# Will this change to a Trainium2 kernel pass its check?

The kernel runs 3 model parts in a row (electra, cnx2, lstm) on the 8 cores of one Trainium2 chip. It is written with Tile and Bass and kept as a source tree under src/, which a build step joins into one file. The check builds it, runs it in the instruction-level simulator with the race detector on, and compares the outputs with a reference. The source before the change passes.

## The change

~~~diff
--- a/src/cnx2/layer.py
+++ b/src/cnx2/layer.py
@@ -1,11 +1,13 @@
 from src.cnx2 import conv, ffn, finish, prepare, response
 from src.common.exchange import Mail
 from src.common.pe import spin
-def run(env, s, loads):
+def run(env, s, loads, work):
     h_mail, y_mail = ([Mail(env, f"c_{n}{h}", renew=h == 1) for h in range(2)] for n in "hy")
     z_mail = Mail(env, "c_z", renew=True)
-    def load(mail):
-        env.stream.issue(s, loads.pop(0), gate=(mail.sent, mail.sent.n))
+    def pause(i, mail):
+        env.stream.issue(s, loads[i], gate=(mail.sent, mail.sent.n))
+        if i in work:
+            work[i](((1, 0), (1, 1), (0, 1)))
     s.meet(env.nc.scalar, env.nc.vector)
     for b in range(2):
         conv.norm(env, s, conv.conv(env, s, b, lambda k: k % 4 if b == 0 else k))
@@ -16,13 +18,13 @@
         prepare.fold_up(env, s, b)
         if b == 0:
             prepare.diagonals(env, s, 1, 0, 3)
-        load(h_mail[1])
+        pause(3 * b, h_mail[1])
         spin(env, s, (1, 0), 3)
         s.need(env.nc.tensor, f"c_wup{b}")
         spin(env, s, (1, 0), 2)
         ffn.up(env, s, b)
         response.share(env, s, b, z_mail)
-        load(z_mail)
+        pause(3 * b + 1, z_mail)
         spin(env, s, (3, 0), 2)
         s.need(env.nc.tensor, "c_gs")
         spin(env, s, (3, 0), 2)
@@ -30,7 +32,7 @@
             prepare.diagonals(env, s, 1, 3, 5)
         response.scale(env, s)
         ffn.down(env, s, b, y_mail)
-        load(y_mail[1])
+        pause(3 * b + 2, y_mail[1])
         if b == 0:
             prepare.diagonals(env, s, 1, 5, 7)
         spin(env, s, (3, 1), 3)
--- a/src/lstm/layer.py
+++ b/src/lstm/layer.py
@@ -4,7 +4,7 @@
 from src.common.pe import spin
 from src.electra import leave
 from src.lstm import prepare, rows
-from src.lstm.config import SLOTS, STEPS, TILES
+from src.lstm.config import STEPS, TILES
 from src.lstm.post import Post
 from src.lstm.recur import Recurrence
 Act = mybir.ActivationFunctionType
@@ -18,7 +18,7 @@
 RESIDUAL = {1: 0, 2: 1, 7: 2, 9: 3}
 STORES = {6: "e_y0all", 7: "l_y1r"}
 QUARTERS = {2: 1, 3: 1, 4: 1, 5: 1}
-SPINS = {0: 2, 1: 2, 3: 1, 4: 1, 5: 4, 7: 1}
+SPINS = {0: 4, 1: 3, 2: 4, 3: 1, 7: 2, 9: 2}
 def run(env, s, loads):
     mails = {n: Mail(env, f"l_{n}") for n in ("x0", "x1", "p0", "p1", "p2", "p3", "o0", "o1", "o2", "o3")}
     posts = [Post(env, s, g, steps, mails[f"x{g % 2}"], mails[f"p{g}"], mails[f"o{g}"], g == 3) for g, steps in enumerate(TILES)]
@@ -48,14 +48,14 @@
 def step(env, s, rec, posts, i, y0):
     nc = env.nc
     if i == 0:
-        env.stream.hold(nc.tensor, "l_bin", "l_win", "l_wback")
-        s.need(nc.tensor, "l_start")
+        env.stream.hold(nc.tensor, "l_bin", "l_wback")
+        s.need(nc.tensor, "l_start", "l_win")
         rec.bias(0)
         rec.gates_h(0, stop=False)
         s.need(nc.tensor, "y1t_first0")
-        rec.gates_x(0, (0, 1, 2, 6, 7, 8))
+        rec.gates_x(0, range(0, 3))
         s.need(nc.tensor, "y1t_first1")
-        rec.ready = s.pe(rec.gates_x(0, (3, 4, 5, 9, 10, 11), stop=True))
+        rec.ready = s.pe(rec.gates_x(0, range(3, 6), stop=True))
         s.need(nc.tensor, "y1t")
     else:
         rec.gates_h(i)
@@ -65,25 +65,23 @@
     rec.cell(i)
     if i + 1 < STEPS:
         rec.bias(i + 1)
-        rec.gates_x(i + 1, range(0, 5))
+        rec.gates_x(i + 1)
     else:
         stage(posts, "1.turn")
         spin(env, s, (0, 0), 1)
     rec.share(i)
     for _ in range(QUARTERS.get(i, 0)):
         y0.quarter(s)
-    if i + 1 < STEPS:
-        rec.gates_x(i + 1, range(5, SLOTS))
-    if i == 0:
+    if i == 1:
         prepare.mlp_columns(env, s)
-    if i == 1:
+    if i == 3:
         prepare.mlp_bias(env, s)
     for name in PLAN.get(i, []):
         stage(posts, name)
-    if i in (1, 2):
-        prepare.mlp_gain(env, s, range(6) if i == 1 else range(6, 12))
-    if i in (2, 3):
-        prepare.mlp_sums(env, s, range(6) if i == 2 else range(6, 12), (3, 0))
+    if i in (3, 4):
+        prepare.mlp_gain(env, s, range(6) if i == 3 else range(6, 12))
+    if i in (4, 5):
+        prepare.mlp_sums(env, s, range(6) if i == 4 else range(6, 12), (3, 0))
     if i in SPINS:
         spin(env, s, (1, 0), SPINS[i])
     if i < 3:
--- a/src/lstm/prepare.py
+++ b/src/lstm/prepare.py
@@ -2,7 +2,8 @@
 from concourse.alu_op_type import AluOpType as Op
 from src.common import columns, fold
 from src.common.arena import BF16
-from src.lstm.config import BATCH, MID, SLOTS, V, weight_slot
+from src.cnx2.config import PAD
+from src.lstm.config import BATCH, MID, SLOTS, UNITS, V, XK, weight_slot
 Act = mybir.ActivationFunctionType
 def initial_rows(env, s):
     nc, a = env.nc, env.arena
@@ -26,6 +27,23 @@
     s.note("l_start", (s.dve, last))
     s.done(s.pe, m, "l_h0p")
     s.done(s.dve, last, "l_c0")
+def join(env, s, g, banks):
+    nc, a, w = env.nc, env.arena, env.arena["l_win"]
+    env.stream.hold(nc.tensor, "l_win", first=2 * g + 2)
+    for c, bank in enumerate(banks):
+        ps = s.take(bank)[:, PAD:PAD + 2 * UNITS].rearrange("p (k u) -> p k u", k=2)
+        for h in range(2):
+            mm = nc.tensor.matmul(ps, lhsT=a["ident"][:], rhs=w[:, XK * h + 2 * c:XK * h + 2 * c + 2, g, :], start=h == 0, stop=h == 1)
+        m, out = s.pe(mm), w[:, 2 * c:2 * c + 2, g, :]
+        if c == 1:
+            s.pe.hold(nc.scalar, m)
+            s.give(bank, s.act, s.act(nc.scalar.activation(out, ps, Act.Copy)))
+        else:
+            s.pe.hold(nc.vector, m)
+            s.give(bank, s.dve, s.dve(nc.vector.tensor_copy(out=out, in_=ps)))
+    s.note("l_win", (s.dve, s.dve.n), (s.act, s.act.n))
+    s.done(s.dve, s.dve.n, "l_win")
+    s.done(s.act, s.act.n, "l_win")
 def mlp_columns(env, s):
     nc, a = env.nc, env.arena
     env.stream.hold(nc.vector, "l_stage")
--- a/src/lstm/recur.py
+++ b/src/lstm/recur.py
@@ -22,9 +22,9 @@
         a = self.env.arena
         self.s.take((0, i % 2))
         return self.gates(i, lambda c: a["ones"][0:1, 0:BATCH], lambda c: a["l_bin"][:], [0], start=True)
-    def gates_x(self, i, slots, stop=False):
+    def gates_x(self, i, slots=range(XK), stop=False):
         a = self.env.arena
-        return self.gates(i, lambda c: a["y1t"][:, c % XK, BATCH * i:BATCH * i + BATCH], lambda c: a["l_win"][:, c, :, :], slots, stop=stop)
+        return self.gates(i, lambda c: a["y1t"][:, c, BATCH * i:BATCH * i + BATCH], lambda c: a["l_win"][:, c, :, :], slots, stop=stop)
     def gates_h(self, i, stop=True):
         a, nc = self.env.arena, self.env.nc
         if i in self.arrived:
--- a/src/schedule.py
+++ b/src/schedule.py
@@ -8,6 +8,7 @@
 from src.electra import loads as eloads
 from src.lstm import layer as lstm
 from src.lstm import loads as lloads
+from src.lstm import prepare as lprepare
 from src.lstm import rows as lrows
 def start(env, s):
     nc, groups = env.nc, env.stream.issue_groups
@@ -30,11 +31,11 @@
         wo, up, md = mlp[0:8], mlp[8:16], mlp[16:22]
         electra.run(env, s, cloads.small(env, 0) + w_in[0:1],
                     lambda: w0[0:1] + thin("sp", 0, 18) + lloads.initial(env),
-                    lambda i: ((lloads.state(env), cloads.small(env, 1)), (thin("pool", 18, 28),))[i])
-        pauses = [w0[1:] + thin("sp", 28, 32), w1[0:1] + w_in[1:3] + up[0:2], w1[1:] + w_in[3:5], w_in[5:7] + up[2:3],
-                  w_in[7:8] + up[3:8] + lloads.mlp_small(env), []]
-        cnx2.run(env, s, pauses)
-        posts = lstm.run(env, s, [wo[0:4], wo[4:8], md[0:2], md[2:4], md[4:6]])
+                    lambda i: ((lloads.state(env), cloads.small(env, 1)), ())[i])
+        pauses = [w0[1:] + thin("sp", 18, 21), w1[0:1] + w_in[1:3] + thin("sp", 21, 23), w1[1:] + w_in[3:5] + thin("sp", 23, 25),
+                  w_in[5:7] + thin("sp", 25, 28), w_in[7:8] + thin("sp", 28, 32) + wo + lloads.mlp_small(env), []]
+        cnx2.run(env, s, pauses, {p: lambda banks, g=g: lprepare.join(env, s, g, banks) for g, p in enumerate((2, 3, 4, 5))})
+        posts = lstm.run(env, s, [up[0:3], up[3:6], up[6:8], md[0:2], md[2:4], md[4:6]])
         banks = [b[:] for b in env.arena.banks]
         for line in (s.pe, s.act, s.dve):
             s.done(line, line.n, *banks)
~~~

## Review

The diff moves projection work into a new join that folds pairs of l_win slots in place, and it renumbers LSTM load groups and stages. This look reads src/lstm/layer.py, changed by the diff, from the top. Which loads does the LSTM issue at each step, and what does PLAN place between the steps?

~~~text
$ cat -n src/lstm/layer.py | sed -n '1,80p'
1	from concourse import mybir
2	from src.common import tables
3	from src.common.exchange import Mail
4	from src.common.pe import spin
5	from src.electra import leave
6	from src.lstm import prepare, rows
7	from src.lstm.config import SLOTS, STEPS, TILES
8	from src.lstm.post import Post
9	from src.lstm.recur import Recurrence
10	Act = mybir.ActivationFunctionType
11	PLAN = {
12	    4: ["0.project"], 5: ["0.flip", "0.share_x"], 6: ["0.scale", "0.up"], 7: ["0.turn", "0.down0"], 8: ["0.down12", "0.share_parts", "1.project"],
13	    9: ["1.flip", "1.share_x", "0.total"], 10: ["0.share_out", "1.scale", "1.up"], 11: ["2.project", "1.down0"],
14	}
15	TAIL = ["3.project", "2.flip", "2.share_x", "3.flip", "3.share_x", "sqrt", "1.down12", "x 1.share_parts", "2.scale", "2.up", "3.scale", "3.up_a",
16	        "2.turn", "3.up_b", "2.down", "2.share_parts", "3.turn", "3.down", "3.share_parts", "1.total", "1.share_out", "2.total", "2.share_out",
17	        "3.total", "3.share_out"]
18	RESIDUAL = {1: 0, 2: 1, 7: 2, 9: 3}
19	STORES = {6: "e_y0all", 7: "l_y1r"}
20	QUARTERS = {2: 1, 3: 1, 4: 1, 5: 1}
21	SPINS = {0: 2, 1: 2, 3: 1, 4: 1, 5: 4, 7: 1}
22	def run(env, s, loads):
23	    mails = {n: Mail(env, f"l_{n}") for n in ("x0", "x1", "p0", "p1", "p2", "p3", "o0", "o1", "o2", "o3")}
24	    posts = [Post(env, s, g, steps, mails[f"x{g % 2}"], mails[f"p{g}"], mails[f"o{g}"], g == 3) for g, steps in enumerate(TILES)]
25	    rec, y0 = Recurrence(env, s), leave.Share(env)
26	    tables.warm(env, s, Act.Sigmoid)
27	    rows.gather(env, s)
28	    for i in range(STEPS):
29	        step(env, s, rec, posts, i, y0)
30	        env.stream.issue(s, loads[i] if i < len(loads) else [], gate=(s.dve, rec.copied))
31	        if i in STORES:
32	            s.done(s.dve, rec.copied, STORES[i])
33	    rec.close()
34	    for name in TAIL:
35	        if name == "sqrt":
36	            tables.warm(env, s, Act.Sqrt)
37	            continue
38	        if name == "3.project":
39	            rec.mails[(STEPS - 1) % 2].arrived.hold(env.nc.tensor, rec.arrived[STEPS])
40	        if name.startswith("x "):
41	            s.need(env.nc.gpsimd, "x3")
42	        stage(posts, name.removeprefix("x "))
43	    s.settle(env.nc.scalar, *(p.o_mail.arrived for p in posts), y0.mail.arrived)
44	    return posts
45	def stage(posts, name):
46	    g, what = name.split(".")
47	    getattr(posts[int(g)], what)()
48	def step(env, s, rec, posts, i, y0):
49	    nc = env.nc
50	    if i == 0:
51	        env.stream.hold(nc.tensor, "l_bin", "l_win", "l_wback")
52	        s.need(nc.tensor, "l_start")
53	        rec.bias(0)
54	        rec.gates_h(0, stop=False)
55	        s.need(nc.tensor, "y1t_first0")
56	        rec.gates_x(0, (0, 1, 2, 6, 7, 8))
57	        s.need(nc.tensor, "y1t_first1")
58	        rec.ready = s.pe(rec.gates_x(0, (3, 4, 5, 9, 10, 11), stop=True))
59	        s.need(nc.tensor, "y1t")
60	    else:
61	        rec.gates_h(i)
62	        for e in (nc.vector, nc.gpsimd):
63	            rec.mails[(i - 1) % 2].arrived.hold(e, rec.arrived[i])
64	        next(p for p in posts if i - 1 in p.steps).keep(i - 1)
65	    rec.cell(i)
66	    if i + 1 < STEPS:
67	        rec.bias(i + 1)
68	        rec.gates_x(i + 1, range(0, 5))
69	    else:
70	        stage(posts, "1.turn")
71	        spin(env, s, (0, 0), 1)
72	    rec.share(i)
73	    for _ in range(QUARTERS.get(i, 0)):
74	        y0.quarter(s)
75	    if i + 1 < STEPS:
76	        rec.gates_x(i + 1, range(5, SLOTS))
77	    if i == 0:
78	        prepare.mlp_columns(env, s)
79	    if i == 1:
80	        prepare.mlp_bias(env, s)
~~~

Line 28-32 issue loads[i] after step i gated on rec.copied, and PLAN starts with 0.project at step 4. The diff replaces stream.issue arguments and adds hold with first=2*g+2. This look follows env.stream from lines 30 and 51. How do issue and hold count a tile, and what does first mean?

~~~text
$ cat -n src/common/stream.py | sed -n '1,80p'
1	RING = 16
2	LOADED = 16
3	class Load:
4	    def __init__(self, name, dst, src):
5	        self.name, self.dst, self.src = name, dst, src
6	class Stream:
7	    def __init__(self, env):
8	        self.env, self.at, self.own, self.here = env, 0, 0, {}
9	        self.ring = [env.tc.alloc_semaphore(f"load{i}") for i in range(RING)]
10	    def issue(self, s, loads, gate=None):
11	        eng = self.env.nc.sync
12	        if gate and loads:
13	            gate[0].hold(eng, gate[1])
14	        for load in loads:
15	            slot, turn = self.at % RING, self.at // RING
16	            self.at += 1
17	            if turn:
18	                eng.wait_ge(self.ring[slot], LOADED * turn)
19	            self.start(s, eng, load, self.ring[slot], LOADED * (turn + 1))
20	    def issue_groups(self, s, eng, *groups):
21	        for group in groups:
22	            self.own += 1
23	            sem = self.env.tc.alloc_semaphore(f"own{self.own}")
24	            for load in group:
25	                self.start(s, eng, load, sem, LOADED * len(group))
26	    def start(self, s, eng, load, sem, count):
27	        eng.dma_start(out=load.dst, in_=load.src).then_inc(sem, LOADED)
28	        self.here.setdefault(load.name, []).append((sem, count))
29	        s.done_at.setdefault((sem, count), []).append(self.env.arena[load.name][:])
30	    def ends(self):
31	        last = {}
32	        for marks in self.here.values():
33	            for sem, count in marks:
34	                last[sem.num] = (sem, max(count, last.get(sem.num, (sem, 0))[1]))
35	        return list(last.values())
36	    def hold(self, engine, *names, first=None):
37	        for name in names:
38	            last = {sem.num: (sem, count) for sem, count in self.here[name][:first]}
39	            for sem, count in last.values():
40	                engine.wait_ge(sem, count)
~~~

Stream.py shows each ring load waits for the prior turn of its slot, and hold takes the marks of a name in issue order, cut off at first where it is given (line 38). hold(first=2g+2) depends on what w_in holds and where it is issued. This look reads src/schedule.py, changed by the diff. What are w_in, up, md, wo and thin, and which runs first?

~~~text
$ cat -n src/schedule.py | sed -n '1,60p'
1	from src.cnx2 import layer as cnx2
2	from src.cnx2 import loads as cloads
3	from src.common import columns, constants, exchange
4	from src.common.lines import section
5	from src.common.map import place
6	from src.electra import layer as electra
7	from src.electra import leave
8	from src.electra import loads as eloads
9	from src.lstm import layer as lstm
10	from src.lstm import loads as lloads
11	from src.lstm import rows as lrows
12	def start(env, s):
13	    nc, groups = env.nc, env.stream.issue_groups
14	    x, small = eloads.first(env)
15	    env.stream.issue(s, x)
16	    env.read_core_index("sp")
17	    groups(s, nc.scalar, small[0:2], small[2:3], small[3:])
18	    constants.build(env, s, 3072)
19	    exchange.hello(env, s)
20	    env.read_core_index("pool")
21	    groups(s, nc.gpsimd, eloads.residual(env), eloads.rows(env), columns.loads(env, "e_stage", eloads.vectors(env)))
22	def run(env):
23	    place(env.arena)
24	    constants.identity(env)
25	    with section(env, "main") as s:
26	        start(env, s)
27	        thin = lambda queue, a, b: lloads.w_back(env, queue)[a:b]
28	        w0, w1 = (cloads.weights(env, b) for b in range(2))
29	        w_in, mlp = lloads.w_in(env), lloads.mlp(env)
30	        wo, up, md = mlp[0:8], mlp[8:16], mlp[16:22]
31	        electra.run(env, s, cloads.small(env, 0) + w_in[0:1],
32	                    lambda: w0[0:1] + thin("sp", 0, 18) + lloads.initial(env),
33	                    lambda i: ((lloads.state(env), cloads.small(env, 1)), (thin("pool", 18, 28),))[i])
34	        pauses = [w0[1:] + thin("sp", 28, 32), w1[0:1] + w_in[1:3] + up[0:2], w1[1:] + w_in[3:5], w_in[5:7] + up[2:3],
35	                  w_in[7:8] + up[3:8] + lloads.mlp_small(env), []]
36	        cnx2.run(env, s, pauses)
37	        posts = lstm.run(env, s, [wo[0:4], wo[4:8], md[0:2], md[2:4], md[4:6]])
38	        banks = [b[:] for b in env.arena.banks]
39	        for line in (s.pe, s.act, s.dve):
40	            s.done(line, line.n, *banks)
41	    leave.store(env)
42	    lrows.store(env)
43	    for p in posts:
44	        p.store()
~~~

Besides schedule.py, the order and size of the l_win loads decide what hold(first=2g+2) covers. The diff names l_win, l_stage, PAD, XK, SLOTS, UNITS and weight_slot. This look greps them over src. Where are l_win, its neighbours and its constants declared, and who reads each?

~~~text
$ grep -rnE 'l_win|l_wup|l_wo|l_wdown|l_md|l_stage|\bXK\b|\bSLOTS\b|\bPAD\b|weight_slot|UNITS =' src
src/cnx2/config.py:10:PAD = HALO
src/cnx2/conv.py:3:from src.cnx2.config import CH, HK, KT, OWN, PAD, TAPS
src/cnx2/conv.py:13:        ps = s.take((0, h))[:, PAD:PAD + HALF]
src/cnx2/conv.py:24:    us = [a.banks[0][:, h, PAD:PAD + HALF].rearrange("p (k t) -> p k t", k=HK) for h in range(2)]
src/cnx2/conv.py:31:    total = s.take((2, 1))[:, PAD:PAD + OWN]
src/cnx2/conv.py:42:    squares = s.take((2, 0))[:, PAD:PAD + OWN]
src/cnx2/ffn.py:3:from src.cnx2.config import COL, HK, KT, MT, OWN, PAD, POS, WIN
src/cnx2/ffn.py:13:    ps = [s.take(bank)[:, PAD:PAD + POS] for bank in UP]
src/cnx2/ffn.py:46:        nc.tensor.matmul(ps[k][:, PAD:PAD + POS], lhsT=w[:, 0, 128 * k:128 * k + 128], rhs=a["c_hid"][:, 0, :], start=True, stop=False)
src/cnx2/ffn.py:53:            mm = nc.tensor.matmul(ps[k][:, PAD:PAD + POS], lhsT=w[:, m, 128 * k:128 * k + 128], rhs=a["c_hid"][:, m, :], start=False, stop=m == 2)
src/lstm/recur.py:5:from src.lstm.config import BATCH, CT, SLOTS, STEPS, V, XK, weight_slot
src/lstm/recur.py:27:        return self.gates(i, lambda c: a["y1t"][:, c % XK, BATCH * i:BATCH * i + BATCH], lambda c: a["l_win"][:, c, :, :], slots, stop=stop)
src/lstm/recur.py:32:        mm = self.gates(i, lambda c: a["l_hT"][:, i, BATCH * c:BATCH * c + BATCH], lambda c: a["l_wback"][:, weight_slot(c), :, :], range(SLOTS), stop=stop)
src/lstm/recur.py:72:        s.done(s.pe, s.pe.n, "l_hT", "l_wback", "l_win", "y1t", "l_bin", "ones", "l_t", "l_o")
src/lstm/config.py:3:SLOTS = 12
src/lstm/config.py:4:XK = 6
src/lstm/config.py:9:def weight_slot(c):
src/lstm/layer.py:7:from src.lstm.config import SLOTS, STEPS, TILES
src/lstm/layer.py:51:        env.stream.hold(nc.tensor, "l_bin", "l_win", "l_wback")
src/lstm/layer.py:76:        rec.gates_x(i + 1, range(5, SLOTS))
src/lstm/plan.py:2:from src.lstm.config import BATCH, H, MID, ROWS, SLOTS, STEPS, UNITS, V
src/lstm/plan.py:3:RECUR = [("l_win", (128, SLOTS, 4, UNITS), BF16), ("l_wback", (128, SLOTS, 4, UNITS), BF16)]
src/lstm/plan.py:4:MLP = [("l_wmup", (128, SLOTS, MID), BF16), ("l_wmdown", (128, 3, H), BF16), ("l_wo", (128, SLOTS, UNITS), BF16)]
src/lstm/plan.py:6:    ("l_bin", (1, 4, UNITS), BF16), ("l_bo", (1, UNITS), BF16), ("l_bmd", (1, UNITS), BF16), ("l_stage", (27, 128), BF16),
src/lstm/plan.py:10:    ("l_h0", (BATCH, H), BF16), ("l_h0p", (BATCH, H), BF16), ("l_c0", (128, V), BF16), ("l_hT", (128, STEPS + 1, SLOTS * BATCH), BF16),
src/lstm/plan.py:15:    ("l_staged", (27, 128), BF16), ("l_y1r", (128, 3, 768), BF16), ("l_tr", (128, SLOTS, ROWS), BF16), ("l_X", (128, 2, SLOTS, ROWS), BF16), ("l_z", (128, 2, MID), BF16), ("l_sums", (128, MID), F32), ("l_zf", (128, MID), F32),
src/lstm/prepare.py:5:from src.lstm.config import BATCH, MID, SLOTS, V, weight_slot
src/lstm/prepare.py:10:    h0 = a["l_h0p"][:].rearrange("b (s c) -> b s c", s=SLOTS)
src/lstm/prepare.py:16:    h0, ps = a["l_h0p"][:].rearrange("b (s c) -> b s c", s=SLOTS), s.take(bank).bitcast(BF16)
src/lstm/prepare.py:18:    for c in range(SLOTS):
src/lstm/prepare.py:19:        mm = nc.tensor.transpose(ps[:, BATCH * c:BATCH * c + BATCH], h0[:, weight_slot(c), :], a["ident"][0:BATCH, 0:BATCH])
src/lstm/prepare.py:22:    m2 = s.dve(nc.vector.tensor_copy(out=a["l_hT"][:, 0, :], in_=ps[:, 0:SLOTS * BATCH]))
src/lstm/prepare.py:31:    env.stream.hold(nc.vector, "l_stage")
src/lstm/prepare.py:32:    out, src = a["l_staged"], a["l_stage"]
src/lstm/prepare.py:35:    m = s.dve(nc.vector.tensor_copy(out=out[0:2 * SLOTS, :].rearrange("n (q r) -> n q r", r=8), in_=src[0:2 * SLOTS, :].rearrange("n (r q) -> n q r", r=8)))
src/lstm/prepare.py:37:    s.done(s.dve, m, "l_stage")
src/lstm/prepare.py:38:    columns.turn(env, s, "l_staged", 27, (3, 1), "l_col", "l_colb")
src/lstm/prepare.py:43:    m = fold.bias(env, s, a["l_wmup"], SLOTS, 3, colb[:, 12:24], col[:, 24:27], a["l_bmup"][:], (3, 1))
src/lstm/prepare.py:60:        mm = nc.tensor.matmul(ps, lhsT=a["ones"][:], rhs=a["l_wmup"][:, k, :], start=k == 0, stop=k == SLOTS - 1)
src/lstm/prepare.py:61:    if ks[-1] == SLOTS - 1:
(59 lines in all)
~~~

Schedule.py: joins run at pauses 2 to 5, after the w_in groups; l_win is declared with shape (128, SLOTS=12, 4, UNITS) in plan.py:3. Pool thin 18 to 28 moves to the sync ring and up goes to the LSTM. This look reads src/lstm/loads.py from the calls at schedule.py:29. Which bytes do w_in[k], w_back, mlp loads and mlp_small cover, and how many loads are there?

~~~text
$ cat -n src/lstm/loads.py | sed -n '1,70p'
1	from concourse import bass
2	from src.common.stream import Load
3	from src.lstm.config import BATCH, CT, SLOTS, UNITS, V
4	def state(env):
5	    a, ins, u0 = env.arena, env.ins, env.pid["pool"] * UNITS
6	    return [Load("l_h0", a["l_h0"][:], ins["lstm_h0"]),
7	            *[Load("l_c0", a["l_c0"][BATCH * j:BATCH * j + BATCH, :], ins["lstm_c0"][:, bass.ds(u0 + V * j, V)]) for j in range(CT)]]
8	def initial(env):
9	    a, ins = env.arena, env.ins
10	    b_in = ins["lstm_b_in"].rearrange("(g u) -> g u", g=4)[:, bass.ds(env.pid["sp"] * UNITS, UNITS)]
11	    return [Load("l_bin", a["l_bin"][:], b_in.unsqueeze(0)), *[Load(f"l_{k}", a[f"l_{k}"][:], ins[f"lstm_{n}"].unsqueeze(0)) for k, n in (("bo", "b_o"), ("bmd", "b_mdown"))]]
12	def w_in(env):
13	    src = env.ins["lstm_w_in"].rearrange("(k p) (g u) -> p k g u", p=128, g=4)[:, :, :, bass.ds(env.pid["sp"] * UNITS, UNITS)]
14	    return [Load("l_win", env.arena["l_win"][:, 6 * h:6 * h + 6, g, :], src[:, 6 * h:6 * h + 6, g, :]) for g in range(4) for h in range(2)]
15	def w_back(env, queue="sp"):
16	    src = env.ins["lstm_w_back"].rearrange("(r s q) (g u) -> r g q s u", r=8, s=SLOTS, q=16, g=4)[:, :, :, :, bass.ds(env.pid[queue] * UNITS, UNITS)]
17	    return [Load("l_wback", env.arena["l_wback"][r:128:8, :, g, :], src[r, g]) for g in range(4) for r in range(8)]
18	def mlp_small(env):
19	    a, ins = env.arena, env.ins
20	    out = [Load("l_stage", a["l_stage"][SLOTS * i:SLOTS * i + SLOTS, :].rearrange("n (r q) -> n r q", r=8), ins[f"lstm_{n}"].rearrange("(r n q) -> n r q", r=8, n=SLOTS))
21	           for i, n in enumerate(("g_m", "b_m"))]
22	    out.append(Load("l_stage", a["l_stage"][2 * SLOTS:2 * SLOTS + 3, :], ins["lstm_b_mup"].rearrange("(n c) -> n c", c=128)))
23	    return out
24	def mlp(env):
25	    a, ins = env.arena, env.ins
26	    wo = ins["lstm_w_o"].rearrange("(r s q) c -> r q s c", r=8, s=SLOTS, q=16)
27	    out = [Load("l_wo", a["l_wo"][r:128:8, :, :], wo[r]) for r in range(8)]
28	    up = ins["lstm_w_mup"].rearrange("(r s q) c -> r q s c", r=8, s=SLOTS, q=16)
29	    out += [Load("l_wmup", a["l_wmup"][r:128:8, :, :], up[r]) for r in range(8)]
30	    down = ins["lstm_w_mdown"].rearrange("(m p) c -> p m c", p=128)
31	    return out + [Load("l_wmdown", a["l_wmdown"][:, :, 256 * n:256 * n + 256], down[:, :, 256 * n:256 * n + 256]) for n in range(6)]
~~~

Loads.py:12-14 gives w_in eight loads, two per g, so the hold of 2*g+2 covers group g, and all eight are issued by pause 4. Open: bank (3,0) now spans steps 4 and 5 around PLAN stages; l_wo is loaded at pause 4. From schedule.py:23, this look reads src/common/map.py. Where do l_wo, l_wback and l_win lie, and beside which tiles?

~~~text
$ cat -n src/common/map.py | sed -n '1,60p'
1	from src.cnx2 import plan as cnx2
2	from src.common import constants
3	from src.common.arena import TOTAL, nbytes
4	from src.electra import plan as electra
5	from src.lstm import plan as lstm
6	def place(a):
7	    small = a.stack(0, constants.PLAN + cnx2.CONSTS + cnx2.SHARED + lstm.CONSTS)
8	    weights = a.stack(small, electra.WEIGHTS)
9	    assert a.stack(small, lstm.MLP + lstm.POST_ROWS) <= weights
10	    kept = a.stack(weights, electra.KEPT + cnx2.MAIL + cnx2.KEPT)
11	    state = a.stack(kept, lstm.STATE)
12	    a.stack(kept + nbytes(*lstm.STATE[0][1:]), lstm.LAST)
13	    a.stack(kept + sum(nbytes(*t[1:]) for t in lstm.STATE[0:3]) + 1024, electra.ROWS)
14	    bridge = a.stack(state, electra.CONSTS + electra.BRIDGE)
15	    work = max(a.stack(bridge, electra.FRONT), a.stack(bridge, electra.BACK), a.stack(state, cnx2.WORK))
16	    cweights = a.stack(work, cnx2.WEIGHTS)
17	    assert a.stack(work, lstm.POST) <= cweights
18	    end = a.stack(cweights, lstm.RECUR + lstm.STORED)
19	    assert end <= TOTAL
~~~

The diff shifts mlp_bias, mlp_gain and mlp_sums to steps 3 to 5 and puts join in this file. This look reads src/lstm/prepare.py around those hunks. Which loads does each of them hold for, and when is bank (3,0) taken and given back?

~~~text
$ cat -n src/lstm/prepare.py | sed -n '7,75p'
7	def initial_rows(env, s):
8	    nc, a = env.nc, env.arena
9	    env.stream.hold(nc.gpsimd, "l_h0")
10	    h0 = a["l_h0p"][:].rearrange("b (s c) -> b s c", s=SLOTS)
11	    m = s.pool(nc.gpsimd.tensor_copy(out=h0.rearrange("b s (q r) -> b s q r", r=8), in_=a["l_h0"][:].rearrange("b (r s q) -> b s q r", r=8, q=16)))
12	    s.note("l_h0p", (s.pool, m))
13	    s.done(s.pool, m, "l_h0", "l_h0p")
14	def initial(env, s, bank):
15	    nc, a = env.nc, env.arena
16	    h0, ps = a["l_h0p"][:].rearrange("b (s c) -> b s c", s=SLOTS), s.take(bank).bitcast(BF16)
17	    s.need(nc.tensor, "l_h0p")
18	    for c in range(SLOTS):
19	        mm = nc.tensor.transpose(ps[:, BATCH * c:BATCH * c + BATCH], h0[:, weight_slot(c), :], a["ident"][0:BATCH, 0:BATCH])
20	    m = s.pe(mm)
21	    s.pe.hold(nc.vector, m)
22	    m2 = s.dve(nc.vector.tensor_copy(out=a["l_hT"][:, 0, :], in_=ps[:, 0:SLOTS * BATCH]))
23	    s.give(bank, s.dve, m2)
24	    env.stream.hold(nc.vector, "l_c0")
25	    last = s.dve(nc.vector.tensor_copy(out=a["l_gc"][:, V:2 * V], in_=a["l_c0"][:]))
26	    s.note("l_start", (s.dve, last))
27	    s.done(s.pe, m, "l_h0p")
28	    s.done(s.dve, last, "l_c0")
29	def mlp_columns(env, s):
30	    nc, a = env.nc, env.arena
31	    env.stream.hold(nc.vector, "l_stage")
32	    out, src = a["l_staged"], a["l_stage"]
33	    s.dve(nc.vector.tensor_copy(out=out[:], in_=src[:]))
34	    s.dve.hold(nc.vector, s.dve.n)
35	    m = s.dve(nc.vector.tensor_copy(out=out[0:2 * SLOTS, :].rearrange("n (q r) -> n q r", r=8), in_=src[0:2 * SLOTS, :].rearrange("n (r q) -> n q r", r=8)))
36	    s.dve.hold(nc.tensor, m)
37	    s.done(s.dve, m, "l_stage")
38	    columns.turn(env, s, "l_staged", 27, (3, 1), "l_col", "l_colb")
39	def mlp_bias(env, s):
40	    nc, a, col, colb = env.nc, env.arena, env.arena["l_col"], env.arena["l_colb"]
41	    env.stream.hold(nc.tensor, "l_wmup")
42	    s.need(nc.tensor, "l_colb")
43	    m = fold.bias(env, s, a["l_wmup"], SLOTS, 3, colb[:, 12:24], col[:, 24:27], a["l_bmup"][:], (3, 1))
44	    s.note("l_bmup", (s.dve, m), (s.pe, s.pe.n))
45	    s.done(s.pe, s.pe.n, "l_colb")
46	def mlp_gain(env, s, ks):
47	    a = env.arena
48	    s.need(env.nc.scalar, "l_bmup", "l_colb")
49	    for k in ks:
50	        w = a["l_wmup"][:, k, :]
51	        m = s.act(env.nc.scalar.activation(w, w, Act.Copy, scale=a["l_col"][:, k:k + 1]))
52	    for name in ("l_wmup", f"l_wmup_{ks[0]}"):
53	        s.note(name, (s.act, m))
54	    s.done(s.act, m, "l_wmup", "l_col")
55	def mlp_sums(env, s, ks, bank):
56	    nc, a = env.nc, env.arena
57	    ps = (s.take(bank) if ks[0] == 0 else a.banks[bank[0]][:, bank[1], :])[:, 0:MID]
58	    s.need(nc.tensor, f"l_wmup_{ks[0]}")
59	    for k in ks:
60	        mm = nc.tensor.matmul(ps, lhsT=a["ones"][:], rhs=a["l_wmup"][:, k, :], start=k == 0, stop=k == SLOTS - 1)
61	    if ks[-1] == SLOTS - 1:
62	        s.pe.hold(nc.vector, s.pe(mm))
63	        m = s.dve(nc.vector.tensor_scalar(out=a["l_sums"][:], in0=ps, scalar1=-1.0, scalar2=None, op0=Op.mult))
64	        s.give(bank, s.dve, m)
65	        s.note("l_sums", (s.dve, m))
66	        s.done(s.pe, s.pe.n, "ones", "l_wmup")
67	        s.done(s.dve, m, "l_sums")
~~~

PLAN at layer.py:12 puts 0.flip and 0.share_x in step 5 and the diff puts the halves of mlp_sums on (3,0) in steps 4 and 5. This look reads src/lstm/post.py, from layer.py:8. Which banks do project, flip and up take, and is (3,0) among them?

~~~text
$ cat -n src/lstm/post.py | sed -n '1,80p'
1	from concourse import bass, mybir
2	from concourse.alu_op_type import AluOpType as Op
3	from src.common import norm
4	from src.common.pe import transpose
5	from src.lstm.config import BATCH, EPS, MID, SLOTS, UNITS, weight_slot
6	Act = mybir.ActivationFunctionType
7	HALF = UNITS // 2
8	RINGS = {"project": (3, 1), "flip": (2, 0), "up": (3, 0), "turn": (2, 1), "down": ((3, 0), (2, 0), (2, 1)), "total": (3, 1)}
9	LAST = {"project": (0, 0), "flip": (0, 1), "up": (1, 0), "turn": (1, 1), "down": ((0, 0), (0, 1), (1, 0)), "total": (1, 1)}
10	class Post:
11	    def __init__(self, env, s, g, steps, x_mail, p_mail, o_mail, last):
12	        self.env, self.s, self.g, self.a, self.nc, self.steps, self.last = env, s, g, env.arena, env.nc, steps, last
13	        self.r, self.ring, self.banks = BATCH * len(steps), g % 2, LAST if last else RINGS
14	        self.x_mail, self.p_mail, self.o_mail = x_mail, p_mail, o_mail
15	    def note(self, key, *marks):
16	        self.s.note(f"{key}{self.g}", *marks)
17	    def need(self, engine, *keys):
18	        self.s.need(engine, *(f"{key}{self.g}" for key in keys))
19	    def before(self, key, engine, n=1):
20	        if self.g >= n:
21	            self.s.need(engine, f"{key}{self.g - n}")
22	    def residual(self):
23	        a, g, r, row = self.a, self.g, self.r, BATCH * self.steps[0]
24	        rows = slice(row % 128, row % 128 + r)
25	        src = a["l_y1r"][rows, row // 128, bass.ds(self.env.pid["pool"] % 4 * UNITS, UNITS)]
26	        self.s.need(self.nc.gpsimd, f"l_y1r{row // 128}")
27	        self.before("xo_made", self.nc.gpsimd, 2)
28	        if rows.start:
29	            self.s.pool.hold(self.nc.gpsimd, self.s.pool.n)
30	        self.note("xres", (self.s.pool, self.s.pool(self.nc.gpsimd.tensor_copy(out=a["l_xres"][0:r, self.ring, :], in_=src))))
31	        if rows.start:
32	            self.s.pool.hold(self.nc.gpsimd, self.s.pool.n)
33	        self.s.done(self.s.pool, self.s.pool.n, "l_xres")
34	    def bias(self, ps, name):
35	        a = self.a
36	        self.env.stream.hold(self.nc.tensor, name)
37	        self.nc.tensor.matmul(ps, lhsT=a["ones"][0:1, 0:self.r], rhs=a[name][:], start=True, stop=False)
38	    def keep(self, step):
39	        a, s, k = self.a, self.s, BATCH * self.steps.index(step)
40	        if self.r == BATCH:
41	            return
42	        if k == 0:
43	            self.before("kept_read", self.nc.vector)
44	        m = s.dve(self.nc.vector.tensor_copy(out=a["l_tr"][:, :, k:k + BATCH], in_=a["l_hT"][:, step + 1, :].rearrange("p (c b) -> p c b", b=BATCH)))
45	        self.note("kept", (s.dve, m))
46	        s.done(s.dve, m, "l_tr", "l_hT")
47	    def project(self):
48	        a, nc, s, g, r = self.a, self.nc, self.s, self.g, self.r
49	        ps, xo = s.take(self.banks["project"])[0:r, 0:UNITS], a["l_xo"][0:r, g, :]
50	        if r == BATCH:
51	            h = lambda c: a["l_hT"][:, self.steps[0] + 1, BATCH * c:BATCH * c + BATCH]
52	        else:
53	            self.need(nc.tensor, "kept")
54	            h = lambda c: a["l_tr"][:, c, 0:r]
55	        self.env.stream.hold(nc.tensor, "l_wo")
56	        self.bias(ps, "l_bo")
57	        for c in range(SLOTS):
58	            mm = nc.tensor.matmul(ps, lhsT=h(c), rhs=a["l_wo"][:, weight_slot(c), :], start=False, stop=c == SLOTS - 1)
59	        m = s.pe(mm)
60	        self.note("kept_read", (s.pe, m))
61	        s.pe.hold(nc.vector, m)
62	        self.need(nc.vector, "xres")
63	        self.before("flipped", nc.vector, 2)
64	        self.before("x_sent", nc.vector, 2)
65	        x = [s.dve(nc.vector.tensor_tensor(out=out, in0=ps, in1=a["l_xres"][0:r, self.ring, :], op=Op.add)) for out in (a["l_xs"][0:r, self.ring, :], xo)]
66	        s.give(self.banks["project"], s.dve, x[1])
67	        self.note("xs", (s.dve, x[0]))
68	        self.note("xo_made", (s.dve, x[1]))
69	        s.dve.hold(nc.vector, x[1])
70	        st = s.dve(nc.vector.bn_stats(out=a["l_st"][0:r, self.ring, :], in_=xo))
71	        self.note("st", (s.dve, st))
72	        s.done(s.pe, m, "l_hT", "l_tr", "l_wo", "l_bo", "ones")
73	        s.done(s.dve, st, "l_xres", "l_xo", "l_st", "l_xs")
74	    def flip(self):
75	        a, nc, s, r, n = self.a, self.nc, self.s, self.r, 2 if self.r > BATCH else 4
76	        ps, xs, w = s.take(self.banks["flip"]), a["l_xs"][0:r, self.ring, :], UNITS // n
77	        self.need(nc.tensor, "xs")
78	        for h in range(n):
79	            mm = transpose(self.env, ps[0:w, r * h:r * h + r], xs[:, w * h:w * h + w], a["ident"][0:r, 0:r])
80	        m = s.pe(mm)
~~~

Map.py:8-9,18 sets l_win and l_wback above cnx2 weights and l_wo over electra.WEIGHTS; post.py:8 gives project (3,1) and flip (2,0), so those two miss (3,0). Open: the join banks from the diff, reached through PAD, in cnx2. Where are (1,0), (1,1), (0,1) taken and given, and is any zero margin kept in them?

~~~text
$ grep -rnE 'take\(|give\(|banks\b|UP\b|DOWN\b|HALO|HALF =|^(HALF|POS|OWN|WIN|PAD|HK|COL)\b|memset|memzero' src/cnx2
src/cnx2/config.py:1:POS, CH, HID = 384, 768, 3072
src/cnx2/config.py:2:OWN, HALO = 48, 3
src/cnx2/config.py:3:WIN = OWN + 2 * HALO
src/cnx2/config.py:7:COL = {"taps": 0, "g": 42, "b": 48, "ls": 54, "b_down": 60, "b_up": 66, "grn": 69}
src/cnx2/config.py:9:HK = KT // 2
src/cnx2/config.py:10:PAD = HALO
src/cnx2/response.py:21:    bank, den, sc, hid = s.take((3, 1)), a["c_den"], a["c_scale"], a["c_hid"]
src/cnx2/response.py:30:    s.give((3, 1), dve, m)
src/cnx2/conv.py:8:HALF = HK * OWN
src/cnx2/conv.py:13:        ps = s.take((0, h))[:, PAD:PAD + HALF]
src/cnx2/conv.py:24:    us = [a.banks[0][:, h, PAD:PAD + HALF].rearrange("p (k t) -> p k t", k=HK) for h in range(2)]
src/cnx2/conv.py:31:    total = s.take((2, 1))[:, PAD:PAD + OWN]
src/cnx2/conv.py:40:    s.give((2, 1), dve, m)
src/cnx2/conv.py:42:    squares = s.take((2, 0))[:, PAD:PAD + OWN]
src/cnx2/conv.py:46:        s.give((0, h), dve, m)
src/cnx2/conv.py:55:    s.give((2, 0), act, m)
src/cnx2/finish.py:2:from src.cnx2.config import HALO, HK, OWN, WIN
src/cnx2/finish.py:15:    pool(nc.gpsimd.tensor_scalar(out=x[:, :, 0:HALO], in0=x[:, :, 0:HALO], scalar1=a["edge"][:, 0:1], scalar2=None, op0=Op.mult))
src/cnx2/finish.py:16:    s.note("c_x'", (pool, pool(nc.gpsimd.tensor_scalar(out=x[:, :, WIN - HALO:], in0=x[:, :, WIN - HALO:], scalar1=a["edge"][:, 1:2], scalar2=None, op0=Op.mult))))
src/cnx2/finish.py:23:        bank = s.take((3, h))
src/cnx2/finish.py:32:            marks.append(dve(nc.vector.tensor_tensor(out=y, in0=ps[:, :, HALO:HALO + OWN], in1=xs[:, :, HALO:HALO + OWN], op=Op.add)))
src/cnx2/finish.py:33:            s.give((3, h), dve, marks[h])
src/cnx2/finish.py:42:        s.give((3, h), dve, m)
src/cnx2/ffn.py:7:UP = ((3, 0), (3, 1), (0, 0))
src/cnx2/ffn.py:12:        zero(env, s.take((k // 2, k % 2)))
src/cnx2/ffn.py:13:    ps = [s.take(bank)[:, PAD:PAD + POS] for bank in UP]
src/cnx2/ffn.py:31:        s.give(UP[m], act, g)
src/cnx2/ffn.py:41:    ps = [s.take((k // 2, k % 2)) for k in range(KT)]
src/cnx2/ffn.py:63:        s.give((k // 2, k % 2), *evac[k])
~~~

The cnx2 lines show UP=(3,0),(3,1),(0,0) at ffn.py:7, all (k//2,k%2) at ffn.py:41, conv on (0,h), and zero at ffn.py:12. No join bank is in UP. Open from map.py:8-9: which tiles of electra.WEIGHTS or lists above them overlie l_wo?

~~~text
$ grep -rnE '^[A-Z_]+ = \[|^ +\("[a-z]_|^def (nbytes|stack)|^[A-Z, ]+ = [0-9]|e_y0all' src
src/electra/config.py:1:ROWS, D, HEADS, E, FF = 640, 512, 8, 64, 2048
src/electra/config.py:2:CORES = 8
src/electra/config.py:7:EPS = 1e-5
src/electra/plan.py:3:WEIGHTS = [
src/electra/plan.py:4:    ("e_wqk", (128, 4, 128), BF16), ("e_wv", (128, 4, 64), BF16), ("e_wo", (128, HEADS, D), BF16),
src/electra/plan.py:5:    ("e_wup", (128, 4, 2048), BF16), ("e_wdown", (128, 16, D), BF16),
src/electra/plan.py:6:    ("e_brow", (128, 2048), BF16),
src/electra/plan.py:8:CONSTS = [
src/electra/plan.py:9:    ("e_bqk", (128, 1), BF16), ("e_bqk32", (128, 1), F32), ("e_bv", (64, 1), BF16), ("e_bv32", (64, 1), F32),
src/electra/plan.py:10:    ("e_vec", (KEEP, 3, D), BF16),
src/electra/plan.py:11:    ("e_res", (KEEP, D), BF16), ("e_stage", (16, 128), BF16), ("col_a", (128, 16), F32),
src/electra/plan.py:13:BRIDGE = [
src/electra/plan.py:14:    ("e_mixT", (64, 648), BF16), ("e_mixR", (128, HEADS, KEEP), BF16), ("e_x1", (KEEP, D), F32), ("e_bias", (KEEP, D), F32), ("e_mv", (KEEP, 8), F32),
src/electra/plan.py:16:FRONT = [
src/electra/plan.py:17:    ("e_x", (128, 5, D), BF16), ("e_xT", (128, 4, 640), BF16), ("e_qT", (128, 640), BF16), ("e_kT", (128, 640), BF16),
src/electra/plan.py:18:    ("e_v", (128, 5, E), BF16), ("e_p", (128, 2, 640), BF16), ("e_pT", (128, 2, 5, 128), BF16), ("e_max", (128, 8), F32), ("e_sum", (128, 8), F32),
src/electra/plan.py:20:BACK = [
src/electra/plan.py:21:    ("e_t", (KEEP, D), F32), ("e_stats", (KEEP, 24), F32), ("e_nx", (KEEP, D), BF16),
src/electra/plan.py:22:    ("e_nT", (128, 4, KEEP), BF16), ("e_hid", (128, 16, KEEP), BF16),
src/electra/plan.py:24:ROWS = [("e_rows", (1, 6, D), BF16)]
src/electra/plan.py:25:KEPT = [("e_y0", (KEEP, D), BF16), ("e_y0all", (KEEP, HEADS, D), BF16)]
src/electra/leave.py:37:        self.mail.send(self.env, a["e_y0all"][:, :, cols], a["e_y0"][:, cols], "repeat", "R p f -> S p R f")
src/electra/leave.py:39:            self.mail.close(s, ["e_y0all"], ["e_y0"])
src/electra/leave.py:42:    al = a["e_y0all"]
src/electra/ffn.py:9:GROUP = 4
src/electra/qkv.py:6:AHEAD = 4
src/cnx2/config.py:1:POS, CH, HID = 384, 768, 3072
src/cnx2/config.py:2:OWN, HALO = 48, 3
src/cnx2/config.py:5:TAPS = 7
src/cnx2/config.py:8:COLS = 72
src/cnx2/plan.py:3:WEIGHTS = [(f"c_{n}{b}", s, BF16) for b in range(2) for n, s in (
src/cnx2/plan.py:5:CONSTS = [(f"c_{n}{b}", s, d) for b in range(2) for n, s, d in (
src/cnx2/plan.py:7:SHARED = [("c_xb", (128, KT, WIN), BF16)]
src/cnx2/plan.py:8:WORK = [
src/cnx2/plan.py:9:    ("c_x", (128, KT, WIN), F32), ("c_u", (128, KT, OWN), BF16), ("c_sq", (128, KT, OWN), BF16), ("c_c", (128, KT, OWN), F32),
src/cnx2/plan.py:10:    ("c_mean", (128, OWN), F32), ("c_std", (128, OWN), F32), ("c_rstd", (128, OWN), F32),
src/cnx2/plan.py:11:    ("c_h0", (128, HK * OWN), BF16), ("c_h1", (128, HK * OWN), BF16), ("c_hid", (128, MT, POS), BF16), ("c_junk", (128, MT, POS), BF16),
src/cnx2/plan.py:12:    ("c_ssq", (128, 4), F32), ("c_size", (128, 3), F32), ("c_sizes", (128, 8, 3), F32), ("c_gs", (128, 4), F32), ("c_den", (128, 4), F32),
src/cnx2/plan.py:13:    ("c_scale", (128, 4), F32), ("c_junk2", (128, 24), F32),
src/cnx2/plan.py:14:    ("c_send", (128, 2, 8, HK * WIN), BF16), ("c_recv", (128, 2, 8, HK * WIN), BF16),
(78 lines in all)
~~~

The plans put only electra.WEIGHTS under lstm.MLP, and e_wup (9728 to 26112 bytes: 1024+512+8192, then +16384) likely overlies l_wo. Not shown: who last reads e_wup. Section at schedule.py:25 comes from src/common/lines.py. Do take, give, note and need order the join banks and the repeated l_win note?

~~~text
$ cat -n src/common/lines.py | sed -n '1,80p'
1	from contextlib import contextmanager
2	class Line:
3	    def __init__(self, tc, name, step=1, fresh=False):
4	        self.sem, self.step, self.n, self.name = tc.alloc_semaphore(name, fresh=fresh), step, 0, name
5	    def __call__(self, inst):
6	        inst.then_inc(self.sem, self.step)
7	        self.n += self.step
8	        return self.n
9	    def hold(self, engine, mark):
10	        engine.wait_ge(self.sem, mark)
11	class Section:
12	    def __init__(self, env, done):
13	        self.env, self.done_at, self.board, self.credit, self.settled = env, done, {}, {}, set()
14	        self.pe, self.act, self.dve, self.pool = env.lines
15	    def done(self, line, mark, *names):
16	        whole = [self.env.arena[n][:] if isinstance(n, str) else self.env.arena.pair_of(n) for n in names]
17	        self.done_at.setdefault((line.sem, mark), []).extend(whole)
18	    def settle(self, engine, *keep):
19	        last, kept = {}, {line.sem.num for line in (*self.env.lines, *keep)}
20	        for line in self.env.transfers:
21	            if line.n and line.sem.num not in kept:
22	                last[line.sem.num] = (line.sem, line.n)
23	                self.settled.add(line.sem.num)
24	        for sem, mark in self.env.stream.ends():
25	            last[sem.num] = (sem, mark)
26	        for sem, mark in last.values():
27	            engine.wait_ge(sem, mark)
28	        dropped = [self.done_at.pop(key) for key in list(self.done_at) if key[0].num in last]
29	        listed = {t.tensor.name for tensors in self.done_at.values() for t in tensors}
30	        bare = {t.tensor.name: t for tensors in dropped for t in tensors if t.tensor.name not in listed}
31	        self.done_at.setdefault((self.pe.sem, self.pe.n), []).extend(bare.values())
32	    def close_lines(self):
33	        for line in (*self.env.lines, *self.env.transfers):
34	            if line.n and line.sem.num not in self.settled:
35	                self.done_at.setdefault((line.sem, line.n), [])
36	    def note(self, name, *marks):
37	        self.board[name] = marks
38	    def need(self, engine, *names):
39	        for name in names:
40	            for line, mark in self.board[name]:
41	                line.hold(engine, mark)
42	    def meet(self, *engines):
43	        for engine in engines:
44	            for line in self.env.lines:
45	                line.hold(engine, line.n)
46	    def give(self, bank, line, mark):
47	        self.credit[bank] = (line, mark)
48	    def take(self, bank):
49	        if bank in self.credit:
50	            line, mark = self.credit.pop(bank)
51	            line.hold(self.env.nc.tensor, mark)
52	        return self.env.arena.banks[bank[0]][:, bank[1], :]
53	@contextmanager
54	def section(env, name):
55	    done = {}
56	    with env.tc.tile_critical(name=name, done=done):
57	        sec = Section(env, done)
58	        yield sec
59	        sec.close_lines()
~~~

Join takes (1,0), (1,1) and (0,1), which ffn.py:12 zeroes and ffn.py:41 takes for down. This look reads src/cnx2/ffn.py at those lines. When is the zeroing done relative to pauses 3 and 4, and does down need its zero margins?

~~~text
$ cat -n src/cnx2/ffn.py | sed -n '8,65p'
8	def up(env, s, b):
9	    nc, a, pe, act, dve = env.nc, env.arena, s.pe, s.act, s.dve
10	    s.need(nc.tensor, f"c_wup{b}", "ones", "zeros")
11	    for k in range(KT if b == 0 else 0):
12	        zero(env, s.take((k // 2, k % 2)))
13	    ps = [s.take(bank)[:, PAD:PAD + POS] for bank in UP]
14	    hall = [a[f"c_hall{h}"][:].rearrange("p r (k t) -> p r k t", k=HK) for h in range(2)]
15	    def part(m, h):
16	        for i in range(HK):
17	            k = HK * h + i
18	            mm = nc.tensor.matmul(ps[m].rearrange("p (r t) -> p r t", t=OWN), lhsT=a[f"c_wup{b}"][:, k, 128 * m:128 * m + 128],
19	                                  rhs=hall[h][:, :, i, :], start=k == 0, stop=k == KT - 1)
20	        return mm
21	    s.need(nc.tensor, "c_hall0")
22	    part(0, 0)
23	    part(1, 0)
24	    s.need(nc.tensor, "c_hall1")
25	    marks = [pe(part(0, 1)), pe(part(1, 1))]
26	    part(2, 0)
27	    marks.append(pe(part(2, 1)))
28	    for m in range(MT):
29	        pe.hold(nc.scalar, marks[m])
30	        g = act(nc.scalar.activation(a["c_hid"][:, m, :], ps[m], Act.Gelu_apprx_tanh, bias=a[f"c_bup{b}"][:, m:m + 1]))
31	        s.give(UP[m], act, g)
32	        act.hold(nc.vector, g)
33	        q = dve(nc.vector.scalar_tensor_tensor(out=a["c_junk"][:, m, :], in0=a["c_hid"][:, m, :], scalar=1.0, in1=a["c_hid"][:, m, :], op0=Op.mult, op1=Op.mult, accum_out=a["c_ssq"][:, m:m + 1]))
34	    s.note("c_ssq", (dve, q))
35	    s.note("c_hid", (act, g))
36	    s.done(pe, pe.n, "c_hall0", "c_hall1", f"c_wup{b}")
37	    s.done(act, g, f"c_bup{b}")
38	    s.done(dve, dve.n, "c_junk", "c_ssq")
39	def down(env, s, b, mail):
40	    nc, a, pe, act, dve = env.nc, env.arena, s.pe, s.act, s.dve
41	    ps = [s.take((k // 2, k % 2)) for k in range(KT)]
42	    w, evac, ls = a[f"c_wdown{b}"], [], a[f"c_col{b}"][:, COL["ls"]:COL["ls"] + KT]
43	    env.stream.hold(nc.tensor, f"c_wdown{b}")
44	    s.need(nc.tensor, "c_hid_0")
45	    for k in range(KT):
46	        nc.tensor.matmul(ps[k][:, PAD:PAD + POS], lhsT=w[:, 0, 128 * k:128 * k + 128], rhs=a["c_hid"][:, 0, :], start=True, stop=False)
47	    s.need(nc.tensor, "c_hid_1", "c_hid_2")
48	    for e in (nc.scalar, nc.vector):
49	        mail[0].sent.hold(e, mail[0].sent.n)
50	        mail[1].sent.hold(e, mail[1].sent.n)
51	    for k in range(KT):
52	        for m in (1, 2):
53	            mm = nc.tensor.matmul(ps[k][:, PAD:PAD + POS], lhsT=w[:, m, 128 * k:128 * k + 128], rhs=a["c_hid"][:, m, :], start=False, stop=m == 2)
54	        mark = pe(mm)
55	        src = windows(ps[k], 0, OWN, 8, WIN)
56	        dst = a["c_send"][:, k // HK, :, :].rearrange("p s (k t) -> p s k t", k=HK)[:, :, k % HK, :]
57	        if k % 2 == 0:
58	            pe.hold(nc.scalar, mark)
59	            evac.append((act, act(nc.scalar.activation(dst, src, Act.Copy, scale=ls[:, k:k + 1]))))
60	        else:
61	            pe.hold(nc.vector, mark)
62	            evac.append((dve, dve(nc.vector.tensor_scalar_mul(dst, src, ls[:, k:k + 1]))))
63	        s.give((k // 2, k % 2), *evac[k])
64	        if k % HK == HK - 1:
65	            h = k // HK
~~~

Lines.py:36-37 and 46-52: take holds PE on the mark that give stored, and note replaces the older marks. Ffn.py:11-12 zeroes whole banks at b=0 alone, take leaves no credit there, and matmuls at 46 write PAD to PAD+POS, so down itself writes no margin. Open: the last PE reader of e_wup, the electra callback. Does the changed kernel pass?

## Verdict

1. Join folds l_win slots c and c+6, which multiply the same y1t[c % XK] (recur.py:27), into slot c; the LSTM then reads six slots. One extra BF16 rounding likely stays within tolerance.
2. Loads: loads.py:14 emits two per g. Pauses 1 to 4 issue indices 1-2, 3-4, 5-6 and 7, before the joins at 2 to 5, so hold(first=2g+2) finds issued loads; stream.py:17-18 keeps each ring count unambiguous.
3. In-place writes: each copy waits for its bank's matmuls, and banks use separate slots. PE needs l_win from the last DVE and ACT marks (lines.py:36-41).
4. Banks: take waits on give (lines.py:46-52). Down reads windows with margins, which ffn.py:11-12 zeroes at b=0 and not at b=1 (windows at ffn.py:55). Join starts at PAD; two units blocks, likely 192 each, equal POS=384, so margins likely survive.
5. l_wmup loads follow steps 0 to 2, before mlp_bias at step 3 (layer.py:28-30, prepare.py:41). Gain needs l_bmup. Bank (3,0) stays held over steps 4 and 5, while project and flip use (3,1) and (2,0) (post.py:8). The tail of step was not read.
6. l_wo now lands at pause 4 over electra weights, likely e_wup. Its last reader was not read, so this weighs most and stays open; electra ran before cnx2 and the gate on z_mail.sent likely orders it.
7. The empty electra callback group was not read either. Likely result: the check passes.

Forecast: passes.

## The check

~~~text
tile_stack_electra_cnx2_lstm.py: 41 modules, 1752 lines
Relative error of output 0 in the simulator: 4.166e-03
Relative error of output 1 in the simulator: 5.172e-03
Relative error of output 2 in the simulator: 6.189e-03
1 passed
~~~

## What the pass rests on

The check passed, with output errors of 4.166e-03, 5.172e-03 and 6.189e-03; the reader of e_wup and the electra callback stay unread. The diff below removes the wait of join on the l_win loads. Does PE stay ordered after those DMA writes by anything else?

In src/lstm/prepare.py, join makes PE wait with env.stream.hold on the first 2*g+2 loads of l_win before its matmuls read both halves of group g. The old hold at step 0 of the LSTM is gone, so this wait is the link from the DMA writes to PE and, through PE, to the DVE and ACT copies that overwrite the low slots. The last group's second load is issued at pause 4, just ahead of its join at pause 5. Without the wait nothing that was read orders that load before the matmul, and the race detector should report a data race on l_win.

~~~diff
--- a/src/lstm/prepare.py
+++ b/src/lstm/prepare.py
@@ -29,7 +29,6 @@
     s.done(s.dve, last, "l_c0")
 def join(env, s, g, banks):
     nc, a, w = env.nc, env.arena, env.arena["l_win"]
-    env.stream.hold(nc.tensor, "l_win", first=2 * g + 2)
     for c, bank in enumerate(banks):
         ps = s.take(bank)[:, PAD:PAD + 2 * UNITS].rearrange("p (k u) -> p k u", k=2)
         for h in range(2):
~~~

Data race: the race detector should raise RaceCondition on l_win between a DMA write issued by the sync queue and a matmul read on PE in join, in src/lstm/prepare.py.

~~~text
tile_stack_electra_cnx2_lstm.py: 41 modules, 1751 lines
E   concourse.bass_interp.WorkerRaceCondition: Worker process crashed during simulation: 1 (exit code 1), 2 (exit code 1), 3 (exit code 1), 4 (exit code 1), 5 (exit code 1), 6 (exit code 1), 7 (exit code 1), 8 (exit code 1)
E   Worker 1 raised bass_rust.RaceCondition: Single-core race (core 0)
E   READ(timed_kernel/l_win_227) without proper synchronization with prior op WRITE(timed_kernel/l_win_227) that updates load14 to 48, but this READ only waited on load14 >= 32. The prior op is SDMA packets on HWDGE queue of SP (qSPDynamicHW) engines 0,1,2,3,4,5,6,7,8,9,10,11,12,13,14,15 (#46 on engine 0).
E   Prior Instruction I-1272 :  SP DMACopy wait:S[load14]>=32 out=[dt.bfloat16@timed_kernel/l_win_227_set+4608:[[9216, 128], [768, 6], [1, 192]], R64[SP_bcreg0_lo:SP_bcreg0_hi]] in=[dt.bfloat16@lstm_w_in_set:R[SP_tmp_4466][[6144, 128], [786432, 6], [1, 192]], R64[SP_bcreg0_lo:SP_bcreg0_hi]] queue=qSPDynamicHW mode=Copy oob_is_err=True cce_op=AluOpType.bypass single_packet=False ant_dge_precooked=True  update:S[load14]+=16 layer=timed_kernel
E   Current Instruction I-1386 :  PE Matmult out=[dt.float32@pair1_set+3:[[1024, 128], [1, 384]]] in=[dt.bfloat16@timed_kernel/l_win_227_set+4608:[[9216, 128], [768, 2], [1, 192]], dt.bfloat16@timed_kernel/ident_96_set:[[128, 128], [1, 128]]] start_tensor_calc=False stop_tensor_calc=True tile_size=(128, 128) tile_position=(0, 0)  update:S[pe]++1 layer=timed_kernel
E   Prior WRITE AP: PhysicalAccessPattern(ap=[[9216, 128], [768, 6], [1, 192]], offset=4608, dtype=dt.bfloat16, dynamic_ap_info=None, memref='timed_kernel/l_win_227', memsetref='timed_kernel/l_win_227_set', shape_register=None, bass_ap=None)
E   Current READ AP: PhysicalAccessPattern(ap=[[9216, 128], [768, 2], [1, 192]], offset=4608, dtype=dt.bfloat16, dynamic_ap_info=None, memref='timed_kernel/l_win_227', memsetref='timed_kernel/l_win_227_set', shape_register=None, bass_ap=None)
E   Shadow view of prior WRITE:872
E   Shadow view of current READ:940
E   Prior Instruction Traceback:
E     File "test_sim_stack_electra_cnx2_lstm.py", line 1161, in test_tile_stack_electra_cnx2_lstm
E       _rtest()
E     File "test_sim_stack_electra_cnx2_lstm.py", line 867, in test_tile_stack_electra_cnx2_lstm
E       _ret = tile_stack_electra_cnx2_lstm_kernel(tc, ins, outs)
E     File "src/main.py:13, in tile_stack_electra_cnx2_lstm_kernel
E       schedule__run(common_env__Env(tc, ins, outs))
E     File "src/schedule.py:37, in schedule__run
E       cnx2_layer__run(env, s, pauses, {p: lambda banks, g=g: lstm_prepare__join(env, s, g, banks) for g, p in enumerate((2, 3, 4, 5))})
E     File "src/cnx2/layer.py:27, in cnx2_layer__run
E       pause(3 * b + 1, z_mail)
E     File "src/cnx2/layer.py:8, in pause
E       env.stream.issue(s, loads[i], gate=(mail.sent, mail.sent.n))
E     File "src/common/stream.py:19, in issue
E       self.start(s, eng, load, self.ring[slot], common_stream__LOADED * (turn + 1))
E     File "src/common/stream.py:27, in start
E       eng.dma_start(out=load.dst, in_=load.src).then_inc(sem, common_stream__LOADED)
E   Current Instruction Traceback:
E     File "test_sim_stack_electra_cnx2_lstm.py", line 1161, in test_tile_stack_electra_cnx2_lstm
E       _rtest()
E     File "test_sim_stack_electra_cnx2_lstm.py", line 867, in test_tile_stack_electra_cnx2_lstm
E       _ret = tile_stack_electra_cnx2_lstm_kernel(tc, ins, outs)
E     File "src/main.py:13, in tile_stack_electra_cnx2_lstm_kernel
E       schedule__run(common_env__Env(tc, ins, outs))
E     File "src/schedule.py:37, in schedule__run
E       cnx2_layer__run(env, s, pauses, {p: lambda banks, g=g: lstm_prepare__join(env, s, g, banks) for g, p in enumerate((2, 3, 4, 5))})
E     File "src/cnx2/layer.py:35, in cnx2_layer__run
E       pause(3 * b + 2, y_mail[1])
E     File "src/cnx2/layer.py:10, in pause
E       work[i](((1, 0), (1, 1), (0, 1)))
E     File "src/schedule.py:37, in <lambda>
...
E     File "src/lstm/prepare.py:35, in lstm_prepare__join
E       mm = nc.tensor.matmul(ps, lhsT=a["ident"][:], rhs=w[:, lstm_config__XK * h + 2 * c:lstm_config__XK * h + 2 * c + 2, g, :], start=h == 0, stop=h == 1)
E   caused by RuntimeError: in instruction I-1386: OpDebugInfo(OpDebugInfoData { op_name: None, tensorizer_id: None, filename: Some("tile_stack_electra_cnx2_lstm.py"), lineno: Some(1160), bass_funcname: Some("lstm_prepare__join"), kernel_name: Some("test_tile_stack_electra_cnx2_lstm:timed_kernel"), 
E   (The other workers' errors are in this exception's `raised`, and on stderr.)
1 failed
~~~

## Why

In src/lstm/prepare.py, join makes PE wait through env.stream.hold on the first 2*g+2 loads of l_win before its matmuls read group g. With only that line removed from the passing version, the run raised RaceCondition: a matmul in join read l_win at offset 4608 after waiting only for load14 >= 32, while the DMA write on the SP queue raises load14 to 48. The printed report pairs a load issued at pause 1 with the join at pause 2, so it shows group 0 alone. The runs do not isolate the bank order, the PSUM margins, the l_win note or the placement of l_wo. With PE holding on the l_win loads before reading them, the source before the change and the changed kernel passed; without join's hold, the changed kernel raced.

Read before the verdict: src/lstm/layer.py:1-80, src/common/stream.py:1-80, src/schedule.py:1-60, src/lstm/loads.py:1-70, src/common/map.py:1-60, src/lstm/prepare.py:7-75, src/lstm/post.py:1-80, src/common/lines.py:1-80, src/cnx2/ffn.py:8-65.
